# Will this change to a Trainium2 kernel pass its check?

The kernel runs 3 model parts in a row (bertl, mixerl, mpt1b) on the 8 cores of one Trainium2 chip. It is written with Tile and Bass and kept as a source tree under src/, which a build step joins into one file. The check builds it, runs it in the instruction-level simulator with the race detector on, and compares the outputs with a reference. The source before the change passes.

## The change

~~~diff
--- a/src/common/output.py
+++ b/src/common/output.py
@@ -1,10 +1,10 @@
 from src.common.ctx import BF
 ROW = {0: 16, 1: 16, 2: 8}
 def buffers(k):
-    return [k.nc.dram_tensor(f"every{i}", list(o.shape), BF, addr_space="Shared") for i, o in enumerate(k.outs)]
-def gather_rows(link, dst, src, i, hold=False, group=None):
-    return link.gather(dst, src, "R (j q) c -> S (j R q) c", hold=hold, group=group, q=ROW[i])
-def store(k, i, rows, cols=slice(None), act=False):
+    return [k.nc.dram_tensor(f"every{i}", list(o.shape), BF, addr_space="Shared") for i, o in enumerate(k.outs[:2])]
+def gather_rows(link, dst, src, i):
+    return link.gather(dst, src, "R (j q) c -> S (j R q) c", q=ROW[i])
+def store(k, out, src, act=False):
     with k.tc.If((k.pid_both if act else k.pid) == 0):
-        (k.nc.scalar if act else k.nc.sync).dma_start(out=k.outs[i][rows, cols], in_=k.every[i][rows, cols])
+        (k.nc.scalar if act else k.nc.sync).dma_start(out=out, in_=src)
 
--- a/src/mixerl/channelnorm.py
+++ b/src/mixerl/channelnorm.py
@@ -19,10 +19,10 @@
         kept = keep(0, marks[0])
         mean, r, _, m = norms.moments(k, ln, 96, EPS, *marks)
         for n in range(2):
-            m = norms.center(k, s.dve, a["n1"][:, c[n]], pair[:96, n, :], mean, r, m, kept)
+            m = norms.center(k, s.dve, a["n1"][:, c[n]], a["x1m"][:, c[n]], mean, r, m, kept)
         s.ends(full[3], a["ot"], a["y0A"], a["ident"])
-        s.ends(kept, a["x1m"], pair)
-        s.ends(m, ln, a["n1"], pair)
+        s.ends(kept, pair)
+        s.ends(m, ln, a["n1"], a["x1m"])
 def flip(k):
     a = k.a
     parts = [(slice(32 * i, 32 * i + 32), a[f"n1T{i}"][:]) for i in range(3)]
--- a/src/mpt1b/plan.py
+++ b/src/mpt1b/plan.py
@@ -16,6 +16,8 @@
     PLAN[f"prp{_i}"] = (100864 + 1024 * _i, (128, 512), BF, 5, 5)
     PLAN[f"ppart{_i}"] = (109056 + 1024 * _i, (128, 512), BF, 5, 5)
 for _i in range(2):
+    PLAN[f"all_y2a{_i}"] = (10240 + 3072 * _i, (128, 1536), BF, 5, 5)
+    PLAN[f"all_y2b{_i}"] = (16384 + 1024 * _i, (128, 512), BF, 5, 5)
     PLAN[f"y2a{_i}"] = (67584 + 3072 * _i, (16, 1536), BF, 5, 5)
     PLAN[f"y2b{_i}"] = (73728 + 1024 * _i, (16, 512), BF, 5, 5)
 
--- a/src/schedule.py
+++ b/src/schedule.py
@@ -53,7 +53,8 @@
 def rows_out(k, link, i, first, last, src):
     output.gather_rows(link, k.every[i][128 * first : 128 * last, :], src, i)
 def store_tile(k, i, j):
-    output.store(k, i, slice(128 * j, 128 * j + 128))
+    tile = slice(128 * j, 128 * j + 128)
+    output.store(k, k.outs[i][tile, :], k.every[i][tile, :])
 def first_link(k):
     a = k.a
     with Link(k, "attention", 5, [a[n][:] for n in ("recvA", "recvB", "allxA0", "allxA1", "allxA2")]) as link:
@@ -76,12 +77,12 @@
     outs = [a[n][:] for n in ("allxB", *(f"rp{j}" for j in range(6)), "ht", "ot")]
     with Link(k, "tokens", 8, [*outs, k.every[0][0:768, :]]) as link:
         mpt1b_loads.up(k)
-        for c, m in [(0, 0), (0, 1), (0, 2), (0, 3), (1, 0)]:
+        for c, m in [(0, 0), (0, 1), (0, 2), (0, 3), (1, 0), (1, 1), (1, 2)]:
             up(k, "wu", f"allxA{c}", f"hidA{c}", m, "bertl")
         outproj.project_b(k)
         early = link.group(4)
         for j in range(6):
-            for c, m in {0: [(1, 1)], 1: [(1, 2)], 2: [(1, 3), (2, 0), (2, 1)], 3: [(2, 2), (2, 3)]}.get(j, []):
+            for c, m in {1: [(1, 3)], 2: [(2, 0), (2, 1)], 3: [(2, 2), (2, 3)]}.get(j, []):
                 up(k, "wu", f"allxA{c}", f"hidA{c}", m, "bertl", drips=1)
             if j == 1:
                 outproj.flip_b(k)
@@ -169,7 +170,7 @@
 def fourth_link(k):
     a = k.a
     copies = iter([*((1, j) for j in range(4)), *((0, j) for j in range(6, 10)), (1, 4), (1, 5)])
-    with Link(k, "mpt", 13, [a[f"prp{i}"][:] for i in range(8)] + [k.every[1][512:768, :], k.every[2][:, :]]) as link:
+    with Link(k, "mpt", 13, [a[f"prp{i}"][:] for i in range(8)] + [k.every[1][512:768, :]] + [a[f"all_y2{p}{g}"][:] for p in "ab" for g in range(2)]) as link:
         for m in range(8):
             mlp.up(k, a[f"pwu{m // 4}"], a["palln"], a["phid"], m, None, 0, wm=m % 4)
             k.stream.drip(m < 4)
@@ -190,7 +191,8 @@
     g, n = mpt1b.PIECES[i]
     mpt1b_finish.finish(k, i)
     if n >= 2:
-        rows, cols = slice(128 * g, 128 * g + 128), slice(0, 1536) if n == 2 else slice(1536, 2048)
-        output.gather_rows(link, k.every[2][rows, cols], k.a[f"y2{'a' if n == 2 else 'b'}{g}"][:], 2)
-        output.store(k, 2, rows, cols, act=(g, n) == (0, 3))
+        part, cols = ("a", slice(0, 1536)) if n == 2 else ("b", slice(1536, 2048))
+        gathered = k.a[f"all_y2{part}{g}"][:]
+        output.gather_rows(link, gathered, k.a[f"y2{part}{g}"][:], 2)
+        output.store(k, k.outs[2][128 * g : 128 * g + 128, cols], gathered, act=(g, n) == (0, 3))
 
~~~

## Review

The change touches output.py, channelnorm.py, mpt1b/plan.py and schedule.py. In the first lines of schedule.py, how do Link, rows_out, store_tile and the early link sections use outputs?

~~~text
$ cat -n src/schedule.py | sed -n '1,80p'
1	from itertools import islice
2	from concourse.mybir import EngineType
3	from src.bertl import config as bertl
4	from src.bertl import loads as bertl_loads
5	from src.bertl import outproj, residual, secondnorm
6	from src.bertl import plan as bertl_plan
7	from src.bertl.attention import group_a, group_b
8	from src.common import consts, gain, mlp, plan, rows, stream
9	from src.common.arena import Arena, plan_of
10	from src.common.ctx import Ctx
11	from src.common.exchange import Link
12	from src.common import output
13	from src.common.section import Sems
14	from src.common.warm import warm
15	from src.mixerl import channelnorm, finish, tokenmix, tokennorm
16	from src.mixerl import config as mixerl
17	from src.mixerl import loads as mixerl_loads
18	from src.mixerl import plan as mixerl_plan
19	from src.mpt1b import config as mpt1b
20	from src.mpt1b import finish as mpt1b_finish
21	from src.mpt1b import fold, norm
22	from src.mpt1b import loads as mpt1b_loads
23	from src.mpt1b import plan as mpt1b_plan
24	def run(tc, ins, outs):
25	    k = Ctx(tc, ins, outs)
26	    k.a = Arena(tc.nc, plan_of([plan.PLAN, bertl_plan.PLAN, mixerl_plan.PLAN, mpt1b_plan.PLAN]))
27	    k.sems, k.stream = Sems(tc), stream.Stream(k)
28	    k.every = output.buffers(k)
29	    with tc.manual_schedule():
30	        tc.nc.scalar.preload_act_table_set("natural_log_exp_and_others")
31	        bertl_loads.head(k)
32	        rows.table(k)
33	        consts.matrices(k)
34	        bertl_loads.value_bias(k)
35	        consts.other_heads(k)
36	        bertl_loads.own_rows(k)
37	        bertl_loads.rest(k)
38	        bertl_loads.vectors(k, "vecs1", mixerl.VECS)
39	        mixerl_loads.weights(k)
40	        first_link(k)
41	        second_link(k)
42	        third_link(k)
43	        fourth_link(k)
44	def up(k, w, x, hid, m, layer, drips=0):
45	    cols, col = ("cols0", bertl.COL["b_up"]) if layer == "bertl" else ("cols1", mixerl.COL["b_c0up"])
46	    mlp.up(k, k.a[w], k.a[x], k.a[hid], m, k.a[cols], col)
47	    k.stream.drip(drips)
48	def down(k, w, hid, j, part, drips=0):
49	    mlp.down(k, k.a[w], k.a[hid], j, k.a[part])
50	    k.stream.drip(drips)
51	def send_part(k, link, dst, src, group=None):
52	    link.scatter(k.a[dst][:], k.a[src][:], "R (S q) n -> S (R q) n", group=group, S=8)
53	def rows_out(k, link, i, first, last, src):
54	    output.gather_rows(link, k.every[i][128 * first : 128 * last, :], src, i)
55	def store_tile(k, i, j):
56	    output.store(k, i, slice(128 * j, 128 * j + 128))
57	def first_link(k):
58	    a = k.a
59	    with Link(k, "attention", 5, [a[n][:] for n in ("recvA", "recvB", "allxA0", "allxA1", "allxA2")]) as link:
60	        group_a(k)
61	        k.pid = k.nc.sync.partition_id()
62	        k.pid_both = k.nc.partition_id([EngineType.SP, EngineType.Activation])
63	        link.scatter(a["recvA"][:], a["mixA"][:], "R p S t -> S p R t")
64	        warm(k, 3, 3)
65	        outproj.project_a(k)
66	        group_b(k, lambda k: outproj.flip(k, "A"))
67	        for c in range(3):
68	            link.gather(a[f"allxA{c}"][:], a["x1TA"][:, c], "R p k t -> S p R k t")
69	        link.scatter(a["recvB"][:], a["mixB"][:], "R p S t -> S p R t")
70	        k.nc.scalar.preload_act_table_set("gelu_apprx_tanh_and_others")
71	        warm(k, 8, 0)
72	        residual.biases(k)
73	        residual.keep(k, "A")
74	def second_link(k):
75	    a = k.a
76	    outs = [a[n][:] for n in ("allxB", *(f"rp{j}" for j in range(6)), "ht", "ot")]
77	    with Link(k, "tokens", 8, [*outs, k.every[0][0:768, :]]) as link:
78	        mpt1b_loads.up(k)
79	        for c, m in [(0, 0), (0, 1), (0, 2), (0, 3), (1, 0)]:
80	            up(k, "wu", f"allxA{c}", f"hidA{c}", m, "bertl")
~~~

In the middle of schedule.py, which links, sections and stores follow the token link, and which tensors does each name as its outputs?

~~~text
$ cat -n src/schedule.py | sed -n '81,140p'
81	        outproj.project_b(k)
82	        early = link.group(4)
83	        for j in range(6):
84	            for c, m in {0: [(1, 1)], 1: [(1, 2)], 2: [(1, 3), (2, 0), (2, 1)], 3: [(2, 2), (2, 3)]}.get(j, []):
85	                up(k, "wu", f"allxA{c}", f"hidA{c}", m, "bertl", drips=1)
86	            if j == 1:
87	                outproj.flip_b(k)
88	                link.gather(a["allxB"][:], a["x1TB"][:], "R p k t -> S p R k t")
89	                consts.columns(k, "vecs1", "cols1", 6)
90	                consts.selectors(k)
91	                residual.keep(k, "B")
92	            down(k, "wd", f"hidA{j // 2}", j % 2, f"part{j}", drips=j < 4)
93	            send_part(k, link, f"rp{j}", f"part{j}", early if j < 4 else None)
94	        for m in range(2):
95	            up(k, "wu", "allxB", "hidB", m, "bertl")
96	        secondnorm.add_kept(k, "A")
97	        for tiles in ([0, 1, 2, 3], [4], [5]):
98	            secondnorm.add_up(k, "A", tiles)
99	        secondnorm.second_norm(k, "A")
100	        rows_out(k, link, 0, 0, 3, a["y0A"][0:48])
101	        tokennorm.norm(k)
102	        link.scatter(a["ht"][:], a["h"][:], "R (j q) (S c) -> S (R q) j c", hold=True, S=8, q=16)
103	        rows_out(k, link, 0, 3, 6, a["y0A"][48:96])
104	        for m in range(2, 4):
105	            up(k, "wu", "allxB", "hidB", m, "bertl", drips=2)
106	        warm(k, 4, 0)
107	        for j in (6, 7):
108	            down(k, "wd", "hidB", j - 6, f"part{j}", drips=j == 6)
109	        mpt1b_loads.down(k)
110	        gain.fold(k, "cwu", "cols1", mixerl.COL["g_c0"], mixerl.COL["b_c0"], mixerl.COL["b_c0up"], 0)
111	        warm(k, 5, 0)
112	        tokenmix.up(k)
113	        k.stream.drip()
114	        tokenmix.down(k)
115	        link.scatter(a["ot"][:], a["o2"][:], "R (S q) j c -> S (j q) (R c)", hold=True, S=8, q=16)
116	def third_link(k):
117	    a = k.a
118	    outs = ("alln0", "alln1", "alln2", *(f"mrp{j}" for j in range(6)), *(f"rp{j}" for j in range(6, 10)), "palln")
119	    with Link(k, "channels", 10, [*(a[n][:] for n in outs), k.every[0][768:1280, :], k.every[1][0:512, :]]) as link:
120	        for j in (8, 9):
121	            down(k, "wd", "hidB", j - 6, f"part{j}")
122	        channelnorm.norm(k)
123	        k.stream.drip(2)
124	        warm(k, 10, 0)
125	        channelnorm.flip(k)
126	        for c in range(3):
127	            link.gather(a[f"alln{c}"][:], a[f"n1T{c}"][:], "R p k t -> S p R k t")
128	        channelnorm.keep(k)
129	        warm(k, 14, 0)
130	        behind = link.group(4)
131	        for j in range(6, 10):
132	            send_part(k, link, f"rp{j}", f"part{j}", behind)
133	        early = link.group(3)
134	        folds, copies = iter(range(16)), iter(range(6))
135	        def unit(name, n_folds, drips=0):
136	            if isinstance(name, tuple):
137	                up(k, "cwu", f"alln{name[0]}", f"mhid{name[0]}", name[1], "mixerl", drips)
138	            else:
139	                down(k, "cwd", f"mhid{name // 2}", name % 2, f"mpart{name}", drips)
140	                if name < 4:
~~~

At the end of schedule.py, how do the third and fourth links and the last store follow one another before the change?

~~~text
$ cat -n src/schedule.py | sed -n '141,195p'
141	                    send_part(k, link, f"mrp{name}", f"mpart{name}", early if name < 3 else None)
142	            for j in islice(copies, drips):
143	                store_tile(k, 0, j)
144	            for _ in range(n_folds):
145	                fold.fold(k, next(folds))
146	        for c in range(2):
147	            for m in range(4):
148	                unit((c, m), 1, drips=c)
149	        unit((2, 0), 1, drips=1)
150	        for j in range(4):
151	            unit(j, 1, drips=j < 3)
152	        for m in range(1, 4):
153	            unit((2, m), 1)
154	        unit(4, 0, drips=1)
155	        finish.finish(k, 0, lambda made: norm.norm(k, made))
156	        unit(5, 0)
157	        secondnorm.add_kept(k, "B")
158	        norm.flip(k)
159	        link.gather(a["palln"][:], a["pnT"][:], "R p k t -> S p R k t")
160	        last = link.group(2)
161	        for j in (4, 5):
162	            send_part(k, link, f"mrp{j}", f"mpart{j}", last)
163	        rows_out(k, link, 1, 0, 4, a["y1"][0:64])
164	        mpt1b_finish.odd_rows(k)
165	        secondnorm.add_up(k, "B", [6, 7, 8, 9])
166	        secondnorm.second_norm(k, "B")
167	        rows_out(k, link, 0, 6, 10, a["y0B"][:])
168	        warm(k, 4, 0)
169	def fourth_link(k):
170	    a = k.a
171	    copies = iter([*((1, j) for j in range(4)), *((0, j) for j in range(6, 10)), (1, 4), (1, 5)])
172	    with Link(k, "mpt", 13, [a[f"prp{i}"][:] for i in range(8)] + [k.every[1][512:768, :], k.every[2][:, :]]) as link:
173	        for m in range(8):
174	            mlp.up(k, a[f"pwu{m // 4}"], a["palln"], a["phid"], m, None, 0, wm=m % 4)
175	            k.stream.drip(m < 4)
176	            store_tile(k, *next(copies))
177	            if m == 3:
178	                finish.finish(k, 1)
179	                rows_out(k, link, 1, 4, 6, a["y1"][64:96])
180	        for i, (g, n) in enumerate(mpt1b.PIECES):
181	            if i in (1, 2):
182	                store_tile(k, *next(copies))
183	            mlp.down(k, a[f"pwd{n}"], a["phid"], g, a[f"ppart{i}"])
184	            link.scatter(a[f"prp{i}"][:], a[f"ppart{i}"][:], "R (S x) n -> S (R x) n", S=8)
185	            if i >= mpt1b.LAG:
186	                finish_piece(k, link, i - mpt1b.LAG)
187	        for i in range(len(mpt1b.PIECES) - mpt1b.LAG, len(mpt1b.PIECES)):
188	            finish_piece(k, link, i)
189	def finish_piece(k, link, i):
190	    g, n = mpt1b.PIECES[i]
191	    mpt1b_finish.finish(k, i)
192	    if n >= 2:
193	        rows, cols = slice(128 * g, 128 * g + 128), slice(0, 1536) if n == 2 else slice(1536, 2048)
194	        output.gather_rows(link, k.every[2][rows, cols], k.a[f"y2{'a' if n == 2 else 'b'}{g}"][:], 2)
195	        output.store(k, 2, rows, cols, act=(g, n) == (0, 3))
~~~

The second link drips twice less after the change because (1, 1) and (1, 2) move to a loop without drips, and the fourth link gathers into new tiles all_y2a and all_y2b. In stream.py, what is dripped, in what order, and who waits for it?

~~~text
$ cat -n src/common/stream.py | sed -n '1,58p'
1	HEAD, DRIP = 12, 2
2	class Stream:
3	    def __init__(self, k):
4	        self.k, self.n, self.ring, self.waiting = k, 0, None, []
5	        self.rings = {n: [k.tc.alloc_semaphore(f"load{n}_{i}") for i in range(n)] for n in (HEAD, DRIP)}
6	        self.turns = dict.fromkeys(self.rings, 0)
7	        self.soft = k.tc.alloc_semaphore("load_soft")
8	        self.gate_sem, self.gates = k.tc.alloc_semaphore("gate"), 0
9	        self.use(HEAD)
10	    def use(self, ring):
11	        self.ring = ring
12	    def _next(self, ring, n=1):
13	        at = self.turns[ring]
14	        self.turns[ring] += n
15	        return [(at + i) % ring for i in range(n)]
16	    def load(self, tensor, parts, queue=None):
17	        k = self.k
18	        sem = self.soft if queue is k.nc.gpsimd else self.rings[self.ring][self._next(self.ring)[0]]
19	        self.n += 1
20	        with k.tc.tile_critical(name=f"load{self.n}", done={(sem, 16 * len(parts)): [tensor[:]]}):
21	            for out, src in parts:
22	                (queue or k.nc.sync).dma_start(out=out, in_=src).then_inc(sem, 16)
23	    def indirect(self, tensors, start):
24	        self.n += 1
25	        with self.k.tc.tile_critical(name=f"load{self.n}", done={(self.soft, 16): [t[:] for t in tensors]}):
26	            start().then_inc(self.soft, 16)
27	    def _pieces(self, tensor, src, c0):
28	        kt, m = tensor.shape[1], tensor.shape[2]
29	        rows = src[:, c0 : c0 + m].rearrange("(k p) m -> p k m", p=128)
30	        step = max(1, 1024 // m)
31	        return [(tensor[:, i : i + step, :], rows[:, i : i + step, :]) for i in range(0, kt, step)]
32	    def weight(self, tensor, src, c0=0):
33	        k, ring, pieces = self.k, self.rings[self.ring], self._pieces(tensor, src, c0)
34	        counts, done = [0] * len(ring), {}
35	        self.n += 1
36	        with k.tc.tile_critical(name=f"load{self.n}", done=done):
37	            for r, (out, rows) in zip(self._next(self.ring, len(pieces)), pieces):
38	                if counts[r]:
39	                    k.nc.sync.wait_ge(ring[r], counts[r])
40	                k.nc.sync.dma_start(out=out, in_=rows).then_inc(ring[r], 16)
41	                counts[r] += 16
42	            done.update({(ring[r], c): [tensor[:]] for r, c in enumerate(counts) if c})
43	    def row(self, tensor, src):
44	        self.load(tensor, [(tensor[:], src[:].unsqueeze(0).broadcast_to(list(tensor.shape)))])
45	    def later(self, src, columns, order):
46	        pieces = [iter(self._pieces(tensor, src, c0)) for tensor, c0 in columns]
47	        self.waiting += [(columns[i][0], *next(pieces[i])) for i in order]
48	    def drip(self, n=1):
49	        k = self.k
50	        for tensor, out, src in self.waiting[:n]:
51	            sem = self.rings[DRIP][self._next(DRIP)[0]]
52	            self.n += 1
53	            self.gates += 1
54	            with k.tc.tile_critical(name=f"load{self.n}", done={(sem, 16): [tensor[:]]}):
55	                k.nc.tensor.nop().then_inc(self.gate_sem, 1)
56	                k.nc.sync.wait_ge(self.gate_sem, self.gates)
57	                k.nc.sync.dma_start(out=out, in_=src).then_inc(sem, 16)
58	        del self.waiting[:n]
~~~

The new tiles take bytes 10240 to 18432 in phase 5. Among the PLAN entries in src, which tiles lie in those bytes, and what phase numbers does each carry?

~~~text
$ grep -rnE '^ *(PLAN|"[A-Za-z0-9_]+": \(|for _)|PLAN\[' src
src/mpt1b/plan.py:2:PLAN = {
src/mpt1b/plan.py:3:    "odd": (6144, (16, 2, 1024), BF, 4, 5),
src/mpt1b/plan.py:4:    "palln": (127488, (128, 8, 8, 32), BF, 4, 5),
src/mpt1b/plan.py:5:    "fold0": (137728, (128, 512), F32, 4, 4),
src/mpt1b/plan.py:6:    "fold1": (139776, (128, 512), F32, 4, 4),
src/mpt1b/plan.py:7:    "phid": (96768, (128, 8, 2, 128), BF, 5, 5),
src/mpt1b/plan.py:8:    "pn": (117248, (96, 1024), BF, 5, 5),
src/mpt1b/plan.py:9:    "pnT": (119296, (128, 8, 32), BF, 5, 5),
src/mpt1b/plan.py:11:for _i, _at in enumerate((187904, 196096, 51200, 59392)):
src/mpt1b/plan.py:12:    PLAN[f"pwd{_i}"] = (_at, (128, 8, 512), BF, 4, 5)
src/mpt1b/plan.py:13:for _i in range(2):
src/mpt1b/plan.py:14:    PLAN[f"pwu{_i}"] = (150016 + 16384 * _i, (128, 16, 512), BF, 2, 5)
src/mpt1b/plan.py:15:for _i in range(8):
src/mpt1b/plan.py:16:    PLAN[f"prp{_i}"] = (100864 + 1024 * _i, (128, 512), BF, 5, 5)
src/mpt1b/plan.py:17:    PLAN[f"ppart{_i}"] = (109056 + 1024 * _i, (128, 512), BF, 5, 5)
src/mpt1b/plan.py:18:for _i in range(2):
src/mpt1b/plan.py:19:    PLAN[f"y2a{_i}"] = (67584 + 3072 * _i, (16, 1536), BF, 5, 5)
src/mpt1b/plan.py:20:    PLAN[f"y2b{_i}"] = (73728 + 1024 * _i, (16, 512), BF, 5, 5)
src/bertl/probs.py:19:        for _, key, queries, cols in _parts(c, r):
src/bertl/plan.py:2:PLAN = {
src/bertl/plan.py:3:    "part": (4384, (128, 10, 2, 2), F32, 0, 1),
src/bertl/plan.py:4:    "bv": (4544, (128, 128), BF, 0, 0),
src/bertl/plan.py:5:    "neg": (4800, (128, 10, 2), F32, 0, 0),
src/bertl/plan.py:6:    "wo": (34816, (128, 8, 1024), BF, 0, 2),
src/bertl/plan.py:7:    "hidB": (38912, (128, 4, 4, 128), BF, 3, 3),
src/bertl/plan.py:8:    "wu": (51200, (128, 8, 512), BF, 0, 3),
src/bertl/plan.py:9:    "wd": (59392, (128, 4, 1024), BF, 0, 3),
src/bertl/plan.py:10:    "recvA": (86016, (128, 8, 96), BF, 0, 1),
src/bertl/plan.py:11:    "recvB": (87552, (128, 8, 64), BF, 0, 2),
src/bertl/plan.py:12:    "y0B": (86016, (64, 1024), BF, 4, 5),
src/bertl/plan.py:13:    "allxB": (100864, (128, 8, 8, 64), BF, 0, 3),
src/bertl/plan.py:14:    "xT0": (129536, (128, 8, 640), BF, 0, 0),
src/bertl/plan.py:15:    "xT1": (139776, (128, 8, 640), BF, 0, 0),
src/bertl/plan.py:16:    "s": (133632, (128, 1024), F32, 1, 3),
src/bertl/plan.py:17:    "t": (137728, (128, 1024), F32, 1, 3),
src/bertl/plan.py:18:    "s2": (141824, (128, 1024), F32, 1, 4),
src/bertl/plan.py:19:    "x1TA": (206336, (128, 3, 8, 32), BF, 1, 1),
src/bertl/plan.py:20:    "t2": (145920, (128, 1024), F32, 2, 4),
src/bertl/plan.py:21:    "wq": (150016, (128, 8, 128), BF, 0, 0),
src/bertl/plan.py:22:    "wk": (152064, (128, 8, 128), BF, 0, 0),
(122 lines in all)
~~~

The list of plan lines stopped before mixerl/plan.py. In that plan, do any entries lie in bytes 10240 to 18432 with a last phase of 5?

~~~text
$ cat -n src/mixerl/plan.py | sed -n '1,25p'
1	from src.common.ctx import BF, F32
2	PLAN = {
3	    "wtu": (6144, (128, 6, 512), BF, 0, 3),
4	    "wtd": (12288, (128, 4, 768), BF, 0, 3),
5	    "cwu": (18432, (128, 8, 512), BF, 0, 4),
6	    "cwd": (26624, (128, 4, 1024), BF, 0, 4),
7	    "r_gt": (79872, (96, 1024), BF, 0, 4),
8	    "r_bt": (81920, (96, 1024), BF, 0, 4),
9	    "r_bcd": (83968, (96, 1024), BF, 0, 4),
10	    "ht": (4544, (128, 6, 128), BF, 1, 3),
11	    "ot": (194048, (96, 1024), BF, 1, 3),
12	    "x1m": (183808, (96, 1024), F32, 3, 4),
13	    "h": (187904, (96, 1024), BF, 3, 3),
14	    "h1": (189952, (128, 4, 128), BF, 3, 3),
15	    "o2": (190976, (128, 6, 128), BF, 3, 3),
16	    "n1": (196096, (96, 1024), BF, 3, 3),
17	    "y1": (204800, (96, 1024), BF, 4, 5),
18	}
19	for _i in range(3):
20	    PLAN[f"n1T{_i}"] = (206848 + 512 * _i, (128, 8, 32), BF, 3, 4)
21	    PLAN[f"alln{_i}"] = (88576 + 4096 * _i, (128, 8, 8, 32), BF, 3, 4)
22	    PLAN[f"mhid{_i}"] = (109056 + 2048 * _i, (128, 4, 2, 128), BF, 4, 4)
23	for _j, _at in enumerate((67584, 69632, 71680, 77824, 133632, 135680)):
24	    PLAN[f"mpart{_j}"] = (115200 + 2048 * _j, (128, 1024), BF, 4, 4)
25	    PLAN[f"mrp{_j}"] = (_at, (128, 1024), BF, 4, 4)
~~~

The new tiles lie at 10240 to 18432, and the first lines of bertl/plan.py showed none there so far. In the rest of that plan, which entries lie in those bytes and until which phase?

~~~text
$ cat -n src/bertl/plan.py | sed -n '1,58p'
1	from src.common.ctx import BF, F32
2	PLAN = {
3	    "part": (4384, (128, 10, 2, 2), F32, 0, 1),
4	    "bv": (4544, (128, 128), BF, 0, 0),
5	    "neg": (4800, (128, 10, 2), F32, 0, 0),
6	    "wo": (34816, (128, 8, 1024), BF, 0, 2),
7	    "hidB": (38912, (128, 4, 4, 128), BF, 3, 3),
8	    "wu": (51200, (128, 8, 512), BF, 0, 3),
9	    "wd": (59392, (128, 4, 1024), BF, 0, 3),
10	    "recvA": (86016, (128, 8, 96), BF, 0, 1),
11	    "recvB": (87552, (128, 8, 64), BF, 0, 2),
12	    "y0B": (86016, (64, 1024), BF, 4, 5),
13	    "allxB": (100864, (128, 8, 8, 64), BF, 0, 3),
14	    "xT0": (129536, (128, 8, 640), BF, 0, 0),
15	    "xT1": (139776, (128, 8, 640), BF, 0, 0),
16	    "s": (133632, (128, 1024), F32, 1, 3),
17	    "t": (137728, (128, 1024), F32, 1, 3),
18	    "s2": (141824, (128, 1024), F32, 1, 4),
19	    "x1TA": (206336, (128, 3, 8, 32), BF, 1, 1),
20	    "t2": (145920, (128, 1024), F32, 2, 4),
21	    "wq": (150016, (128, 8, 128), BF, 0, 0),
22	    "wk": (152064, (128, 8, 128), BF, 0, 0),
23	    "wv": (154112, (128, 8, 128), BF, 0, 0),
24	    "q0": (156160, (128, 1280), BF, 0, 1),
25	    "q1": (158720, (128, 1280), BF, 0, 1),
26	    "k0": (161280, (128, 1280), BF, 0, 1),
27	    "k1": (163840, (128, 1280), BF, 0, 1),
28	    "v": (168960, (128, 10, 256), BF, 0, 1),
29	    "nm": (174080, (128, 10, 128), BF, 0, 1),
30	    "mixA": (176640, (128, 8, 96), BF, 0, 1),
31	    "mixB": (178176, (128, 8, 64), BF, 0, 1),
32	    "xbA": (183808, (96, 1024), F32, 0, 1),
33	    "xbB": (187904, (64, 1024), F32, 0, 2),
34	    "xoA": (202240, (96, 1024), BF, 0, 1),
35	    "xoB": (204288, (64, 1024), BF, 0, 1),
36	    "nrmB": (192000, (64, 1024), BF, 1, 2),
37	    "nrmA": (196096, (96, 1024), BF, 1, 1),
38	    "r_bab": (198144, (96, 1024), F32, 0, 2),
39	    "x1TB": (202240, (128, 8, 64), BF, 2, 2),
40	    "y0A": (209408, (96, 1024), BF, 2, 4),
41	}
42	for _i, _n in enumerate(("bo", "ga", "ba", "gm", "bm", "bd")):
43	    PLAN["r_" + _n] = (67584 + 2048 * _i, (96, 1024), BF, 0, 4 if _n in ("gm", "bm") else 2)
44	for _i in range(3):
45	    PLAN[f"allxA{_i}"] = (88576 + 4096 * _i, (128, 8, 8, 32), BF, 0, 2)
46	    PLAN[f"hidA{_i}"] = (203264 + 2048 * _i, (128, 4, 2, 128), BF, 2, 2)
47	for _i in range(4):
48	    PLAN[f"p{_i}"] = (109056 + 2048 * _i, (128, 2, 512), BF, 1, 1)
49	PLAN["ls"] = (117248, (128, 512), F32, 1, 1)
50	PLAN["rec"] = (119296, (128, 512), F32, 1, 1)
51	for _j in range(10):
52	    PLAN[f"x{_j}"] = (109056 + 2048 * _j, (128, 1024), BF, 0, 0)
53	for _j in range(6):
54	    PLAN[f"part{_j}"] = (109056 + 2048 * _j, (128, 1024), BF, 2, 3)
55	    PLAN[f"rp{_j}"] = (121344 + 2048 * _j, (128, 1024), BF, 1, 3)
56	for _j in range(4):
57	    PLAN[f"part{6 + _j}"] = (43008 + 2048 * _j, (128, 1024), BF, 3, 4)
58	    PLAN[f"rp{6 + _j}"] = (100864 + 2048 * _j, (128, 1024), BF, 4, 4)
~~~

Plans show odd at 6144 with 4096 bytes, to 10240, and wtu and wtd in the new bytes only to phase 3. In mlp.py, what do up and down read, and what do they free?

~~~text
$ cat -n src/common/mlp.py | sed -n '1,35p'
1	from src.common.ctx import ACT
2	from src.common.section import Section
3	def _pair(k):
4	    k.unit = (k.unit + 1) % 2
5	    return k.unit
6	def up(k, w, x, hid, m, cols, col, wm=None):
7	    nc, a = k.nc, k.a
8	    i = _pair(k)
9	    wm = m if wm is None else wm
10	    kt, n = x.shape[2], 8 * x.shape[3]
11	    with Section(k, "up") as s:
12	        bank = a.pairs[i][:, 0, :n]
13	        for f in range(kt):
14	            mm = nc.tensor.matmul(bank, lhsT=w[:, f, wm * 128 : (wm + 1) * 128], rhs=x[:, :, f, :], start=f == 0, stop=f == kt - 1)
15	        full = s.pe.mark(mm)
16	        s.act.wait(full)
17	        out = hid[:, m].rearrange("p j (r q) -> p r j q", q=16)
18	        b = cols[:, col + m : col + m + 1] if cols is not None else 0.0
19	        e = s.act.mark(nc.scalar.activation(out=out, in_=bank.rearrange("p (r j q) -> p r j q", r=8, q=16), func=ACT.Gelu_apprx_tanh, bias=b))
20	        s.ends(full, w, x)
21	        s.ends(e, a.pairs[i], hid, *([cols] if cols is not None else []))
22	def down(k, w, hid, j, part):
23	    nc, a = k.nc, k.a
24	    i = _pair(k)
25	    kt = hid.shape[1]
26	    with Section(k, "down") as s:
27	        for n in range(part.shape[1] // 512):
28	            bank = a.pairs[i][:, n, :]
29	            for f in range(kt):
30	                mm = nc.tensor.matmul(bank, lhsT=hid[:, f, j, :], rhs=w[:, f, n * 512 : (n + 1) * 512], start=f == 0, stop=f == kt - 1)
31	            full = s.pe.mark(mm)
32	            out = part[:, n * 512 : (n + 1) * 512]
33	            s.act.wait(full)
34	            s.ends(s.act.mark(nc.scalar.copy(out=out, in_=bank)), a.pairs[i], part)
35	        s.ends(full, w, hid)
~~~

The change takes two drips out of the second link, and stream.py drops nothing but what is dripped. By later, drip, drips and waiting in src, how many pieces wait, in what order, how many drips run, and does any other file in src drip, or flush stream.waiting?

~~~text
$ grep -rnE 'drip\(|drips|waiting|\.later\(' src
src/mpt1b/loads.py:2:    k.stream.later(k.ins["mpt1b_w_up"], [(k.a["pwu0"], 0), (k.a["pwu1"], 512)], [0, 1] * 8)
src/mpt1b/loads.py:4:    k.stream.later(k.ins["mpt1b_w_down"], [(k.a[f"pwd{i}"], 512 * i) for i in range(4)], [2, 2, 3, 0, 1, 2, 3, 0, 1, 2, 3, 0, 1, 0, 1, 3])
src/schedule.py:44:def up(k, w, x, hid, m, layer, drips=0):
src/schedule.py:47:    k.stream.drip(drips)
src/schedule.py:48:def down(k, w, hid, j, part, drips=0):
src/schedule.py:50:    k.stream.drip(drips)
src/schedule.py:85:                up(k, "wu", f"allxA{c}", f"hidA{c}", m, "bertl", drips=1)
src/schedule.py:92:            down(k, "wd", f"hidA{j // 2}", j % 2, f"part{j}", drips=j < 4)
src/schedule.py:105:            up(k, "wu", "allxB", "hidB", m, "bertl", drips=2)
src/schedule.py:108:            down(k, "wd", "hidB", j - 6, f"part{j}", drips=j == 6)
src/schedule.py:113:        k.stream.drip()
src/schedule.py:123:        k.stream.drip(2)
src/schedule.py:135:        def unit(name, n_folds, drips=0):
src/schedule.py:137:                up(k, "cwu", f"alln{name[0]}", f"mhid{name[0]}", name[1], "mixerl", drips)
src/schedule.py:139:                down(k, "cwd", f"mhid{name // 2}", name % 2, f"mpart{name}", drips)
src/schedule.py:142:            for j in islice(copies, drips):
src/schedule.py:148:                unit((c, m), 1, drips=c)
src/schedule.py:149:        unit((2, 0), 1, drips=1)
src/schedule.py:151:            unit(j, 1, drips=j < 3)
src/schedule.py:154:        unit(4, 0, drips=1)
src/schedule.py:175:            k.stream.drip(m < 4)
src/common/stream.py:4:        self.k, self.n, self.ring, self.waiting = k, 0, None, []
src/common/stream.py:47:        self.waiting += [(columns[i][0], *next(pieces[i])) for i in order]
src/common/stream.py:48:    def drip(self, n=1):
src/common/stream.py:50:        for tensor, out, src in self.waiting[:n]:
src/common/stream.py:58:        del self.waiting[:n]
~~~

loads.py queues 16 and 16 pieces. The drips printed are complete: 7+4+4+1+1+2+4+1+3+1+4=32 pieces before, 30 after, so the last pieces of pwd1 and pwd3 stay unloaded and nothing flushes. Which code in the libraries reports a read of such bytes?

~~~text
$ grep -rnE '[Uu]ninitiali[sz]ed|read.before.write|[Bb]ad read|never written|not written|unwritten|[Ss]tale (read|data|bytes)' lib/concourse
(library or docs, not printed)
~~~

Two weights now keep old bytes in their last piece, with pwd1 in bytes of hidA0 and x1TB and pwd3 in bytes of wd. The library grep pointed to bass_interp_rust.pyi lines 453 to 465 for the read check. By what rule there does the simulator raise on unwritten bytes or bytes of another tensor, and is that the default?

~~~text
$ cat -n lib/concourse/bass_interp_rust.pyi | sed -n '440,475p'
(library or docs, not printed)
~~~

The read rule decides how a missing load shows. The order of PIECES decides which read of pwd1 or pwd3 comes first. In mpt1b/config.py, what does PIECES hold, and which pwd tile does each down meet?

~~~text
$ cat -n src/mpt1b/config.py | sed -n '1,3p'
1	EPS = 1e-5
2	LAG = 3
3	PIECES = [(g, n) for g in range(2) for n in range(3)] + [(0, 3), (1, 3)]
~~~

PIECES meets pwd1 at (0, 1) and pwd3 at (0, 3), and the tracker, with its check of reads on as by default, raises where a read finds bytes not written or last written through a different tensor. The strongest hazard is 32 pieces queued, 30 dripped. The question left to the run is whether the simulator reports the read of pwd1's last piece, or whether something stops the kernel earlier.

## Verdict

1. The change moves up (1, 1) and (1, 2) to the loop of schedule.py line 79, which passes no drips; before, line 85 dripped one piece after each.
2. mpt1b/loads.py queues 16 pieces of w_up and 16 of w_down. Before, the drips were 7+4+4+1+1+2+4+1+3+1+4=32 (lines 85, 92, 105, 108, 113, 123, 148, 149, 151, 154, 175). Now they are 30, and the grep over src shows no flush.
3. The order in loads.py ends in 1, 3: the fourth pieces of pwd1 and pwd3 are never loaded. Likely no build check notices. mlp.down reads every k row, and PIECES meets pwd1 at i=1. Its last 2048 bytes, 196096+6144=202240 to 204288, lie over x1TB and hidA0. By the ShadowMemory stub such a read raises while check_uninitialized_reads is on, which is its default: bad read.
4. all_y2a and all_y2b fill 10240 to 18432; wtu and wtd there end in phase 3, odd ends at 10240, cwu starts at 18432. The Tile order behind them and the encoder's acceptance of (j R q) rows in SBUF stay open, likely harmless.

Forecast: bad read.

## The check

~~~text
tile_stack_bertl_mixerl_mpt1b.py: 41 modules, 1415 lines
E   concourse.bass_interp.WorkerFailure: Worker process crashed during simulation: 1 (exit code 1), 2 (exit code 1), 3 (exit code 1), 4 (exit code 1), 5 (exit code 1), 6 (exit code 1), 7 (exit code 1), 8 (exit code 1)
E   Worker 1 raised RuntimeError: Attempt to read data for sbuf tensor timed_kernel/pwd1_1936 (id: 116) accessed memory that's potentially conflicting with
E     - timed_kernel/x1TB_1467 (debug: Some(OpDebugInfo(OpDebugInfoData { op_name: None, tensorizer_id: None, filename: Some("tile_stack_bertl_mixerl_mpt1b.py"), lineno: Some(474), bass_funcname: Some("common_arena__Arena.__getitem__"), kernel_name: Some("test_tile_stack_bertl_mixerl_mpt1b:timed_kernel"), 
E    [len(self.mem_ids) = 185]
E   caused by RuntimeError: in instruction I-3046: OpDebugInfo(OpDebugInfoData { op_name: None, tensorizer_id: None, filename: Some("tile_stack_bertl_mixerl_mpt1b.py"), lineno: Some(854), bass_funcname: Some("common_mlp__down"), kernel_name: Some("test_tile_stack_bertl_mixerl_mpt1b:timed_kernel"), 
E   (The other workers' errors are in this exception's `raised`, and on stderr.)
1 failed
~~~

## Finding the cause

In the run, the read of pwd1 in mlp.down met bytes of x1TB. Restoring one drip after down at j=0 and j=2 gives 2, 2, 4, 3 drips for j=0 to 3, as before. The question now is whether the kernel passes with 32 drips again.

The message names a read of pwd1 in mlp.down that meets bytes last written as x1TB. loads.py queues 32 pieces, 16 of w_up and 16 of w_down, and Stream.drip starts each load from that list. The change moved up (1, 1) and (1, 2) to the first loop of second_link, which passes no drips, where line 85 had dripped once after each; the drips fell from 32 to 30. The order in loads.py ends in 1, 3, so the fourth pieces of pwd1 and pwd3 were left in the list. pwd1's fourth piece lies at 202240 to 204288, and x1TB at 202240 to 203264. The reader at piece (0, 1) comes first, ahead of pwd3's at (0, 3).

~~~diff
--- a/src/schedule.py
+++ b/src/schedule.py
@@ -90,7 +90,7 @@
                 consts.columns(k, "vecs1", "cols1", 6)
                 consts.selectors(k)
                 residual.keep(k, "B")
-            down(k, "wd", f"hidA{j // 2}", j % 2, f"part{j}", drips=j < 4)
+            down(k, "wd", f"hidA{j // 2}", j % 2, f"part{j}", drips=(2, 1, 2, 1, 0, 0)[j])
             send_part(k, link, f"rp{j}", f"part{j}", early if j < 4 else None)
         for m in range(2):
             up(k, "wu", "allxB", "hidB", m, "bertl")
~~~

The kernel likely passes: all 32 pieces are dripped, each j has as many drips as before the change, and pwd1 and pwd3 are loaded in full before their reads. What stays open is the gather into the SBUF tiles all_y2a and all_y2b, which likely runs as the failing run got through the build.

~~~text
tile_stack_bertl_mixerl_mpt1b.py: 41 modules, 1415 lines
Relative error of output 0 in the simulator: 3.098e-03
Relative error of output 1 in the simulator: 4.506e-03
Relative error of output 2 in the simulator: 5.263e-03
1 passed
~~~

## Why

In src/schedule.py the change moved up (1, 1) and (1, 2) of second_link into a loop that passes no drips, so the pieces dripped fell from 32 to 30. src/mpt1b/loads.py queues 32, and Stream.drip takes them in order; the two left over were the fourth pieces of pwd1 and pwd3. The failing run stopped in mlp.down, where a read of pwd1 met bytes of x1TB; pwd3 was not named. Giving the down calls at j=0 and j=2 one more drip each, with the rest of the change kept, made the kernel pass. That patch restored both the total and the count at each j, so the runs do not separate the two.

In these runs, the kernel with 30 drips for 32 queued pieces failed, and the versions with 32 passed.

Read before the verdict: src/schedule.py:1-80, src/schedule.py:81-140, src/schedule.py:141-195, src/common/stream.py:1-58, src/mixerl/plan.py:1-25, src/bertl/plan.py:1-58, src/common/mlp.py:1-35, lib/concourse/bass_interp_rust.pyi:440-475, src/mpt1b/config.py:1-3.
